# Will this change to a Trainium2 kernel pass its check?

The kernel runs 3 model parts in a row (ditl, santa, persimmon) on the 8 cores of one Trainium2 chip. It is written with Tile and Bass and kept as a source tree under src/, which a build step joins into one file. The check builds it, runs it in the instruction-level simulator with the race detector on, and compares the outputs with a reference. The source before the change passes.

## The change

~~~diff
--- a/src/ditl/layer.py
+++ b/src/ditl/layer.py
@@ -11,6 +11,7 @@
         (nc.sync, nc.scalar)[i % 2].dma_start(out=m.x[p : p + n, :], in_=rows)
     weights.q(env)
     weights.k(env)
+    weights.v(env, (0,))
 def vectors(env):
     pack = columns.Pack(env.ditl.rows)
     for name in ("b_mod", "b_q", "b_k", "b_up"):
@@ -34,8 +35,7 @@
         pack.turn(nc, env.arena.bank(7), c.ident)
         pack.out(nc, m.bmod[:], "b_mod", "b_up")
         qkv.prepare(env, m)
-        env.stream.hold()
-        weights.v(env)
+        weights.v(env, (1,))
         weights.mod(env, 1)
         mod.columns(env, m, 0, 1)
         ln.scale_first(env, m, turned)
--- a/src/ditl/mod.py
+++ b/src/ditl/mod.py
@@ -33,8 +33,6 @@
     with section(env, f"a_columns{part}", which) as s:
         for i in range(n):
             last = nc.tensor.matmul(ps[:, i : i + 1], z[:, i * 128 : (i + 1) * 128], c.ones[0:8, 0:1], start=True, stop=True)
-        if part == 0:
-            env.stream.go(nc.tensor)
         nc.vector.wait_ge(s.pe.sem, s.pe.up(last))
         k = s.dve.up(nc.vector.tensor_tensor(out=m.cols[:, first : first + n], in0=ps[:, 0:n], in1=m.bmod[:, first : first + n], op=ADD))
         nc.vector.wait_ge(s.dve.sem, k)
--- a/src/ditl/weights.py
+++ b/src/ditl/weights.py
@@ -9,8 +9,8 @@
     rows(env, "q", (2, 3), js)
 def k(env, js=None):
     rows(env, "k", (4, 5), js)
-def v(env):
-    rows(env, "v", (6, 7))
+def v(env, js):
+    rows(env, "v", (6, 7), js)
 def out(env):
     rows(env, "o", (8, 9))
 def up(env, js):
~~~

## Review

The diff drops env.stream.hold() in src/ditl/layer.py and env.stream.go in src/ditl/mod.py, and loads v in two halves, the first one earlier. Where are hold, go and the weights.v calls used across src/?

~~~text
$ grep -rnE 'stream\b|weights\.(v|q|k|mod|out|up|down)\(|\.hold\(|\.go\(' src
src/ditl/layer.py:8:    weights.mod(env, 0)
src/ditl/layer.py:12:    weights.q(env)
src/ditl/layer.py:13:    weights.k(env)
src/ditl/layer.py:37:        env.stream.hold()
src/ditl/layer.py:38:        weights.v(env)
src/ditl/layer.py:39:        weights.mod(env, 1)
src/ditl/layer.py:56:        env.stream.hold()
src/ditl/layer.py:57:        weights.out(env)
src/ditl/layer.py:58:        weights.up(env, range(0, 8))
src/ditl/layer.py:73:    env.stream.hold()
src/ditl/layer.py:75:    weights.down(env, range(0, 2))
src/ditl/layer.py:78:    weights.down(env, range(2, 8))
src/ditl/mod.py:18:    nc, c, n, w = env.nc, env.consts, TILES[part], env.stream.get(f"a_mod{part}")
src/ditl/mod.py:37:            env.stream.go(nc.tensor)
src/ditl/attention.py:15:                env.stream.go(nc.tensor)
src/ditl/weights.py:4:    env.stream.load(f"a_mod{part}", [128, cols.stop - cols.start], lambda t: [(t[:], env.ins["ditl_w_mod"][:, cols])], slot=part)
src/ditl/weights.py:7:        env.stream.load(f"a_{name}{j}", [128, 4, 1024], lambda t, j=j: [(t[:], tiled(env.ins[f"ditl_w_{name}"], 4 * j, 4))], slot=slots[j])
src/ditl/weights.py:19:        env.stream.load(f"a_up{j}", [128, 8, 512], lambda t, part=part: [(t[:], tiled(env.ins["ditl_w_up"], 0, 8, part))], slot=(10, 11, 0, 1, 2, 3, 4, 5)[j])
src/ditl/ffn.py:11:            ps, w = a.bank(4 + j % 4), env.stream.get(f"a_up{j}")
src/ditl/ffn.py:32:            w = env.stream.get(f"a_down{k // 4}")
src/ditl/qkv.py:14:    ws = [env.stream.get(f"a_{name}{j}") for j in range(2)]
src/ditl/qkv.py:37:    ws = [env.stream.get(f"a_v{j}") for j in range(2)]
src/ditl/out.py:15:    ws = [env.stream.get(f"a_o{j}") for j in range(2)]
src/ditl/out.py:24:                env.stream.go(nc.tensor)
src/main.py:5:from src.common.stream import Stream
src/main.py:22:        env.stream = Stream(env)
src/common/env.py:7:        self.stream = self.consts = self.pid = None
src/santa/layer.py:15:    weights.out(env, range(4))
src/santa/layer.py:27:        env.stream.hold()
src/santa/layer.py:28:        weights.out(env, range(4, 8))
src/santa/layer.py:29:        weights.up(env, (0, 1))
src/santa/layer.py:32:        env.stream.hold()
src/santa/layer.py:33:        weights.up(env, (2, 3))
src/santa/layer.py:65:    tc, m, stream = env.tc, env.santa, env.stream
src/santa/layer.py:66:    stream.hold()
src/santa/layer.py:67:    weights.down(env)
src/santa/layer.py:72:            stream.pause()
src/santa/layer.py:78:            stream.pause()
src/santa/layer.py:86:    tc, m, c, stream = env.tc, env.santa, env.persimmon, env.stream
src/santa/layer.py:89:        stream.pause()
(71 lines in all)
~~~

The grep shows hold at src/ditl/layer.py lines 37, 56 and 73, go at mod.py line 37, attention.py line 15 and out.py line 24, and Stream imported from src/common/stream.py. It did not show the definitions. What do hold, go, load and get in that file do?

~~~text
$ cat -n src/common/stream.py | sed -n '1,70p'
1	from src.common.types import BF16, KB
2	SLOT = 8 * KB
3	SLOTS = 12
4	RING = 104 * KB
5	CACHE = 80 * KB
6	class Stream:
7	    def __init__(self, env):
8	        self.env, self.loads = env, {}
9	        self.sems = [env.tc.alloc_semaphore(f"slot{i}") for i in range(SLOTS + 3)]
10	        self.gate, self.held, self.opened, self.passed = env.tc.alloc_semaphore("gate"), 0, 0, 0
11	        self.paused = env.tc.alloc_semaphore("paused")
12	    def hold(self):
13	        self.held += 1
14	    def pause(self):
15	        self.held += 1
16	        self.passed = self.held
17	        with self.env.tc.tile_critical(name="pause", done={(self.paused, 1): []}):
18	            self.env.nc.sync.wait_ge(self.gate, self.held)
19	            self.env.nc.sync.nop().then_inc(self.paused, 1)
20	    def go(self, engine):
21	        self.opened += 1
22	        engine.nop().then_inc(self.gate, 1)
23	    def load(self, name, shape, srcs, slot):
24	        at = RING + slot * SLOT if slot < SLOTS else CACHE + (slot - SLOTS) * SLOT
25	        t = self.env.arena.place(f"w_{name}", shape, BF16, at)
26	        parts, done, sem = srcs(t), {}, self.sems[slot]
27	        with self.env.tc.tile_critical(name=f"load_{name}", done=done):
28	            if self.passed < self.held:
29	                self.passed = self.held
30	                self.env.nc.sync.wait_ge(self.gate, self.held)
31	            for view, src in parts:
32	                self.env.nc.sync.dma_start(out=view, in_=src).then_inc(sem, 16)
33	            done[(sem, 16 * len(parts))] = [t[:]]
34	        self.loads[name] = t
35	        return t
36	    def get(self, name):
37	        return self.loads[name]
~~~

stream.py lines 12 to 32 show that hold raises a target, load makes nc.sync wait for it once, and go increments gate; load places a tile at RING plus slot times SLOT for slots below 12, and from CACHE on for the others, with a per-slot semaphore. What is the order of loads, holds and compute in src/ditl/layer.py, and what surrounds both hunks?

~~~text
$ cat -n src/ditl/layer.py | sed -n '1,80p'
1	from src.common import columns, consts, exchange, tokens, warm
2	from src.common.types import ACT, ALL
3	from src.ditl import attention, ffn, ln, mod, out, plan, qkv, weights
4	from src.santa import weights as santa_weights
5	def start(env):
6	    nc, m = env.nc, env.ditl
7	    nc.scalar.preload_act_table(ACT.Tanh)
8	    weights.mod(env, 0)
9	    mod.load(env, m)
10	    for i, (p, n, rows) in enumerate(tokens.own_rows(env.ins["ditl_x"], env.pid)):
11	        (nc.sync, nc.scalar)[i % 2].dma_start(out=m.x[p : p + n, :], in_=rows)
12	    weights.q(env)
13	    weights.k(env)
14	def vectors(env):
15	    pack = columns.Pack(env.ditl.rows)
16	    for name in ("b_mod", "b_q", "b_k", "b_up"):
17	        pack.load(env.nc.gpsimd, name, env.ins["ditl_" + name])
18	    qkv.load(env, env.ditl)
19	    return pack
20	def attention_half(env):
21	    nc, tc = env.nc, env.tc
22	    m = env.ditl = env.arena.table("a", plan.TABLE)
23	    nc.vector.memset(m.v[:], 1.0)
24	    landing = [m.z0[:], m.z1[:], m.q[0:64, 0], m.q[64:128, 1], m.k[0:64, 0], m.k[64:128, 1], m.v[:, :, :, 0:64], m.mixes[:]]
25	    with tc.collective(replica_groups=ALL, shared_outs=landing, sems=6) as cc:
26	        start(env)
27	        c = consts.build(env)
28	        pack = vectors(env)
29	        mod.silu(env, m)
30	        mod.compute(env, m, 0, 1)
31	        exchange.gather(cc, 0, m.z0[:], m.part0[:], "R i f -> S R (i f)")
32	        turned = ln.first(env, m)
33	        consts.build_rest(env)
34	        pack.turn(nc, env.arena.bank(7), c.ident)
35	        pack.out(nc, m.bmod[:], "b_mod", "b_up")
36	        qkv.prepare(env, m)
37	        env.stream.hold()
38	        weights.v(env)
39	        weights.mod(env, 1)
40	        mod.columns(env, m, 0, 1)
41	        ln.scale_first(env, m, turned)
42	        consts.build_sums(env)
43	        warm.up(env, 5, 7)
44	        for i, (name, own, dst) in enumerate((("q", m.qo, m.q), ("k", m.ko, m.k))):
45	            qkv.turned(env, m, name, own, 48 + 8 * i, i)
46	            for h in range(2):
47	                rows, last = slice(64 * h, 64 * h + 64), h == 1
48	                if i == 0:
49	                    exchange.scatter(cc, 1, dst[rows, h], own[rows].rearrange("p s (g i) -> p s g i", g=2), "R p S g i -> S p g R i", wait=last, acquire=dst[:])
50	                else:
51	                    exchange.scatter(cc, 2, dst[rows, h], own[rows], "R p S t -> S p R t", wait=last, acquire=dst[:])
52	        qkv.values(env, m)
53	        exchange.scatter(cc, 3, m.v[:, :, :, 0:64], m.vo[:].rearrange("p s (h f) -> p s h f", h=2), "R p S h f -> S p R h f", acquire=m.v[:])
54	        mod.compute(env, m, 1, 1)
55	        exchange.gather(cc, 4, m.z1[:], m.part1[:], "R i f -> S R (i f)")
56	        env.stream.hold()
57	        weights.out(env)
58	        weights.up(env, range(0, 8))
59	        mod.load_gates(env, m)
60	        warm.up(env, 8, 7)
61	        attention.run(env, m)
62	        for g, mix in enumerate((m.mix0, m.mix1)):
63	            exchange.scatter(cc, 5, m.mixes[:, :, g, :], mix[:], "R p (S i) -> S p R i", wait=g == 1, acquire=m.mixes[:])
64	        mod.columns(env, m, 1, 1)
65	        mod.gate(env, m, 0, 0)
66	        warm.up(env, 8, 7)
67	def feed_forward_half(env, load_next):
68	    m = env.ditl
69	    out.run(env, m)
70	    mod.gate(env, m, 1, 0)
71	    warm.up(env, 5, 7)
72	    out.norm_second(env, m)
73	    env.stream.hold()
74	    santa_weights.projections(env)
75	    weights.down(env, range(0, 2))
76	    load_next(env)
77	    ffn.up(env, m)
78	    weights.down(env, range(2, 8))
79	    ffn.down(env, m)
80	def finish(env, cc, slot):
~~~

layer.py lines 12 to 39 show v0 would now load right after k, and v1 where v loaded before, without the hold; line 22 places plan.TABLE. Slots 6 and 7 of the ring begin at 152 KB and 160 KB (RING 104 KB plus 6 or 7 times 8 KB). Which tiles in src/ditl/plan.py lie there?

~~~text
$ cat -n src/ditl/plan.py | sed -n '1,60p'
1	from src.common.types import BF16, F32, KB
2	A = 4 * KB
3	TABLE = {
4	    "x": ([128, 1024], BF16, A),
5	    "x1": ([128, 1024], F32, A + 2 * KB),
6	    "xn": ([128, 1024], BF16, A + 6 * KB),
7	    "work": ([128, 64], F32, A + 8 * KB),
8	    "own": ([128, 32], F32, A + 8 * KB + 256),
9	    "cond": ([1, 128], BF16, A + 40 * KB),
10	    "th": ([1, 128], F32, A + 41 * KB),
11	    "srow": ([1, 128], BF16, A + 42 * KB),
12	    "sc": ([128, 1], BF16, A + 8 * KB + 448),
13	    "cols": ([128, 48], F32, A + 8 * KB + 480),
14	    "bmod": ([128, 96], F32, A + 8 * KB + 672),
15	    "rows": ([96, 128], BF16, A + 9 * KB + 32),
16	    "part0": ([16, 128], BF16, A + 9 * KB + 288),
17	    "part1": ([32, 128], BF16, A + 9 * KB + 544),
18	    "y": ([128, 1024], BF16, A + 10 * KB),
19	    "pt": ([128, 2, 8, 512], BF16, A + 12 * KB),
20	    "hid": ([128, 32, 128], BF16, A + 28 * KB),
21	    "h": ([128, 8, 128], BF16, A + 28 * KB),
22	    "qo": ([128, 8, 128], BF16, A + 30 * KB),
23	    "ko": ([128, 8, 128], BF16, A + 32 * KB),
24	    "vo": ([128, 8, 128], BF16, A + 34 * KB),
25	    "brow": ([128, 1024], BF16, A + 76 * KB),
26	    "q": ([128, 2, 2, 8, 64], BF16, A + 44 * KB),
27	    "k": ([128, 2, 8, 128], BF16, A + 48 * KB),
28	    "v": ([128, 8, 2, 65], BF16, A + 52 * KB),
29	    "mw": ([128, 4, 128], BF16, A + 54 * KB + 256),
30	    "mixq": ([128, 8, 128], BF16, A + 55 * KB + 256),
31	    "rec": ([128, 4, 4], F32, A + 57 * KB + 256),
32	    "mix0": ([128, 512], BF16, A + 58 * KB),
33	    "mix1": ([128, 512], BF16, A + 59 * KB),
34	    "mixes": ([128, 8, 2, 64], BF16, A + 60 * KB),
35	    "h2": ([128, 8, 128], BF16, A + 62 * KB),
36	    "gate0": ([128, 1024], F32, A + 68 * KB),
37	    "gate1": ([128, 1024], F32, A + 72 * KB),
38	    "tmp": ([128, 1024], F32, A + 80 * KB),
39	    "z0": ([8, 2048], BF16, A + 84 * KB),
40	    "z1": ([8, 4096], BF16, A + 88 * KB),
41	    "bgate": ([1, 2, 1024], BF16, A + 96 * KB),
42	}
~~~

plan.py lines 2 to 41 put the highest tile, bgate, at 100 KB with 4 KB, so it ends at 104 KB where RING begins: no TABLE tile reaches slots 6 or 7. The count of gate remains. Under what condition does src/ditl/attention.py, which the first grep showed calling go at line 15, open it?

~~~text
$ cat -n src/ditl/attention.py | sed -n '1,60p'
1	from src.ditl.pipeline import Pipeline, Unit
2	from src.common.section import section
3	from src.common.types import AX, BF16, MUL
4	from src.ditl import config as cfg
5	def unit(env, m, g, h):
6	    nc, c, index = env.nc, env.consts, 2 * g + h
7	    lo, free = 64 * h, 64 - 64 * h
8	    queries = m.q[:, h, g].rearrange("p r i -> p (r i)")
9	    keys = m.k[:, h].rearrange("p r t -> p (r t)")
10	    def score(i):
11	        def f(pair, b):
12	            q = queries[:, i * 128 : (i + 1) * 128]
13	            last = nc.tensor.matmul(pair[:, b, :], q, keys[:, b * 512 : (b + 1) * 512], start=True, stop=True)
14	            if index + i + b == 0:
15	                env.stream.go(nc.tensor)
16	            return last
17	        return f
18	    def maxima(i):
19	        return lambda pair: (pair.rearrange("p b f -> p (b f)"), m.mw[:, index, free + i : free + i + 1])
20	    def key(j):
21	        def f(bank):
22	            last = nc.tensor.matmul(bank, keys[:, j * 128 : (j + 1) * 128], queries, start=True, stop=True)
23	            return last, bank, m.pt[:, index % 2, j, :]
24	        return f
25	    def turn(t):
26	        return nc.tensor.transpose(t, m.mw[:, index, :], c.ident[:])
27	    def shift(t):
28	        out = queries[free : free + 64].rearrange("p (b f) -> p b f", b=4)
29	        src = t[free : free + 64].unsqueeze(1).broadcast_to([64, 4, 128])
30	        return nc.vector.tensor_tensor(out=out, in0=src, in1=c.blocks[free : free + 64], op=MUL)
31	    def weigh(j, bank):
32	        for i in range(4):
33	            last = nc.tensor.matmul(bank[:, 65 * i : 65 * i + 65], m.pt[:, index % 2, j, i * 128 : (i + 1) * 128], m.v[:, j, h, :],
34	                                    start=j == 0 and i == 0, stop=j == 7, skip_group_check=True)
35	        return last
36	    def norm(s, bank):
37	        out = bank[:, 0:260].rearrange("p (t f) -> p t f", t=4)
38	        rec = m.rec[:, index, :]
39	        n = s.dve.up(nc.vector.reciprocal(rec, out[:, :, 64]))
40	        nc.vector.wait_ge(s.dve.sem, n)
41	        s.dve.up(nc.vector.tensor_tensor(out=m.mixq[:, 4 * g : 4 * g + 4, lo : lo + 64], in0=out[:, :, 0:64],
42	                                         in1=rec.unsqueeze(2).broadcast_to([128, 4, 64]), op=MUL))
43	    def after(s, bank, n):
44	        t, mix = bank.bitcast(BF16)[:, 0:512], (m.mix0, m.mix1)[g]
45	        nc.tensor.wait_ge(s.dve.sem, n)
46	        for i in range(4):
47	            last = nc.tensor.transpose(t[:, i * 128 : (i + 1) * 128], m.mixq[:, 4 * g + i, :], c.ident[:])
48	        nc.scalar.wait_ge(s.pe.sem, s.pe.up(last))
49	        s.act.up(nc.scalar.copy(mix[:], t))
50	        s.free(s.act, mix)
51	    return Unit([score(i) for i in range(4)], [maxima(i) for i in range(4)], turn, shift, [key(j) for j in range(8)], weigh, norm, after if h else None)
52	def run(env, m):
53	    c = env.consts
54	    with section(env, "a_attention") as s:
55	        Pipeline(env, s, cfg.SCALE).run([unit(env, m, g, h) for g in range(2) for h in range(2)])
56	        s.free(s.pe, m.q, m.k, m.v, m.pt, m.mw, m.mixq, c.ident, *env.arena.banks(*range(8)))
57	        s.free(s.dve, m.q, m.mw, m.rec, m.mixq, c.blocks, *env.arena.banks(*range(8)))
58	        s.free(s.act, m.pt, *env.arena.banks(*range(8)))
~~~

attention.py line 15 opens gate once, when index, i and b are all zero (line 14), so the count stays paired: one hold and one go left together. Still open: who else owns bytes of slots 6 and 7 early, and any fixed count on gate. Which lines in src/ place tiles, name RING, or use gate, held, passed or opened?

~~~text
$ grep -rnE '\.place\(|\.table\(|RING|CACHE|\.gate\b|\.held|\.passed|\.opened|slot=|attention_half|def place|def table' src
src/ditl/layer.py:20:def attention_half(env):
src/ditl/layer.py:22:    m = env.ditl = env.arena.table("a", plan.TABLE)
src/ditl/layer.py:65:        mod.gate(env, m, 0, 0)
src/ditl/layer.py:70:    mod.gate(env, m, 1, 0)
src/ditl/weights.py:4:    env.stream.load(f"a_mod{part}", [128, cols.stop - cols.start], lambda t: [(t[:], env.ins["ditl_w_mod"][:, cols])], slot=part)
src/ditl/weights.py:7:        env.stream.load(f"a_{name}{j}", [128, 4, 1024], lambda t, j=j: [(t[:], tiled(env.ins[f"ditl_w_{name}"], 4 * j, 4))], slot=slots[j])
src/ditl/weights.py:19:        env.stream.load(f"a_up{j}", [128, 8, 512], lambda t, part=part: [(t[:], tiled(env.ins["ditl_w_up"], 0, 8, part))], slot=(10, 11, 0, 1, 2, 3, 4, 5)[j])
src/schedule.py:5:    ditl.attention_half(env)
src/schedule.py:8:    santa.attention_half(env)
src/common/norm.py:18:def places(env, first, n):
src/common/arena.py:12:    def place(self, name, shape, dtype, at):
src/common/arena.py:18:    def table(self, layer, rows):
src/common/arena.py:21:            setattr(out, name, self.place(f"{layer}_{name}", shape, dtype, at))
src/common/stream.py:4:RING = 104 * KB
src/common/stream.py:5:CACHE = 80 * KB
src/common/stream.py:10:        self.gate, self.held, self.opened, self.passed = env.tc.alloc_semaphore("gate"), 0, 0, 0
src/common/stream.py:13:        self.held += 1
src/common/stream.py:15:        self.held += 1
src/common/stream.py:16:        self.passed = self.held
src/common/stream.py:18:            self.env.nc.sync.wait_ge(self.gate, self.held)
src/common/stream.py:21:        self.opened += 1
src/common/stream.py:22:        engine.nop().then_inc(self.gate, 1)
src/common/stream.py:24:        at = RING + slot * SLOT if slot < SLOTS else CACHE + (slot - SLOTS) * SLOT
src/common/stream.py:25:        t = self.env.arena.place(f"w_{name}", shape, BF16, at)
src/common/stream.py:28:            if self.passed < self.held:
src/common/stream.py:29:                self.passed = self.held
src/common/stream.py:30:                self.env.nc.sync.wait_ge(self.gate, self.held)
src/common/consts.py:23:    nc, c = env.nc, env.arena.table("const", TABLE)
src/santa/layer.py:8:    env.santa = env.arena.table("b", plan.TABLE)
src/santa/layer.py:16:def attention_half(env):
src/santa/weights.py:4:    load("b_kv", [128, 2, 2, 8, 128], lambda t: [(t[:, i], ins[n].rearrange("(h p k) c -> p h k c", **shape)) for i, n in enumerate(("santa_w_k", "santa_w_v"))], slot=8)
src/santa/weights.py:5:    load("b_q", [128, 2, 8, 256], lambda t: [(t[:], ins["santa_w_q"].rearrange("(h p k) c -> p h k c", **shape))], slot=9)
src/santa/weights.py:8:        env.stream.load(f"b_o{j}", [128, 2, 2048], lambda t, j=j: [(t[:], tiled(env.ins["santa_w_o"], 2 * j, 2))], slot=4 + j)
src/santa/weights.py:11:        env.stream.load(f"b_up{j}", [128, 4, 1024], lambda t, j=j: [(t[:], tiled(env.ins["santa_w_up"], 4 * j, 4))], slot=j)
src/santa/weights.py:14:        env.stream.load(f"b_down{j}", [128, 2, 2048], lambda t, j=j: [(t[:], tiled(env.ins["santa_w_down"], 2 * j, 2))], slot=4 + j)
src/persimmon/layer.py:5:    m = env.persimmon = env.arena.table("c", plan.TABLE)
src/persimmon/layer.py:33:    turns.place(env, m)
src/persimmon/weights.py:4:        env.stream.load(f"c_k{j}", [128, 8, 512], lambda t, j=j: [(t[:], w[:, 8 * j : 8 * j + 8, :])], slot=12 + j)
src/persimmon/weights.py:8:        env.stream.load(f"c_v{j}", [128, 8, 512], lambda t, j=j: [(t[:], w[:, 8 * j : 8 * j + 8, :])], slot=8 + j)
src/persimmon/weights.py:11:    env.stream.load(f"c_w{n}", [128, 16, 256], lambda t: [(t[:], env.ins[f"persimmon_w_{n}"].rearrange("(p k) c -> p k c", k=16))], slot=9 + i)
(43 lines in all)
~~~

The grep shows gate waited on in stream.py lines 18 and 30 and raised in line 22, with relative counts and no fixed number; arena.py line 12 defines place. Which bytes does place give slots 6 and 7?

~~~text
$ cat -n src/common/arena.py | sed -n '1,50p'
1	from src.common.types import F32, KB, P
2	SLAB = 207 * KB
3	BANK = 512
4	class Arena:
5	    def __init__(self, nc, stack):
6	        self.nc = nc
7	        self.base = -(-nc.sbuf_base // 32) * 32
8	        self.slab = stack.enter_context(nc.sbuf_tensor("slab", [P, SLAB // 4], F32))
9	        assert nc.sbuf_base == self.base + SLAB
10	        pairs = [nc.alloc_psum_tensor(f"pair{i}", [P, 2, BANK], F32) for i in range(2)]
11	        self.psum = [pairs[0], pairs[0], pairs[1], pairs[1], *(nc.alloc_psum_tensor(f"bank{i}", [P, 1, BANK], F32) for i in range(4, 8))]
12	    def place(self, name, shape, dtype, at):
13	        size = 4 if dtype == F32 else 2
14	        for d in shape[1:]:
15	            size *= d
16	        assert at % 32 == 0 and at + size <= SLAB, (name, at, size)
17	        return self.nc.alloc_sbuf_tensor_at(name, list(shape), dtype, offset=self.base + at)
18	    def table(self, layer, rows):
19	        out = Table()
20	        for name, (shape, dtype, at) in rows.items():
21	            setattr(out, name, self.place(f"{layer}_{name}", shape, dtype, at))
22	        return out
23	    def bank(self, i, n=1):
24	        return self.psum[i][:, :, :] if n == 2 else self.psum[i][:, i % 2 if i < 4 else 0, :]
25	    def banks(self, *which):
26	        return list({id(self.psum[i]): self.psum[i] for i in which}.values())
27	class Table:
28	    pass
~~~

layer.py lines 14 and 38 of the changed file pass (0,) and (1,) to weights.v, and the grep showed weights.py line 7 indexing slots[j]. How does rows in src/ditl/weights.py turn js into names, slots and semaphores, so that both a_v0 and a_v1 are loaded once?

~~~text
$ cat -n src/ditl/weights.py | sed -n '1,26p'
1	from src.common.weights import tiled
2	def mod(env, part):
3	    cols = (slice(0, 2048), slice(2048, 6144))[part]
4	    env.stream.load(f"a_mod{part}", [128, cols.stop - cols.start], lambda t: [(t[:], env.ins["ditl_w_mod"][:, cols])], slot=part)
5	def rows(env, name, slots, js=None):
6	    for j in js if js is not None else range(len(slots)):
7	        env.stream.load(f"a_{name}{j}", [128, 4, 1024], lambda t, j=j: [(t[:], tiled(env.ins[f"ditl_w_{name}"], 4 * j, 4))], slot=slots[j])
8	def q(env, js=None):
9	    rows(env, "q", (2, 3), js)
10	def k(env, js=None):
11	    rows(env, "k", (4, 5), js)
12	def v(env):
13	    rows(env, "v", (6, 7))
14	def out(env):
15	    rows(env, "o", (8, 9))
16	def up(env, js):
17	    for j in js:
18	        part = (512 * j, 512 * j + 512)
19	        env.stream.load(f"a_up{j}", [128, 8, 512], lambda t, part=part: [(t[:], tiled(env.ins["ditl_w_up"], 0, 8, part))], slot=(10, 11, 0, 1, 2, 3, 4, 5)[j])
20	def down(env, js):
21	    rows(env, "down", (6, 7, 10, 11, 0, 1, 2, 3), js)
~~~

arena.py line 17 places bytes at a fixed offset; weights.py lines 6 and 7 load a_v0 into slot 6 and a_v1 into slot 7 once each under the change. Still open: const tiles in the ring, and what runs on nc.sync. Which consts offsets, columns calls and sync users does src/common hold?

~~~text
$ grep -rnE 'common/consts.py:|F32, [A-Z0-9]|KB \+|BF16, [0-9C]|nc\.sync|columns\(env|engines? ?=|\bsync\b' src/common
src/common/arena.py:1:from src.common.types import F32, KB, P
src/common/stream.py:18:            self.env.nc.sync.wait_ge(self.gate, self.held)
src/common/stream.py:19:            self.env.nc.sync.nop().then_inc(self.paused, 1)
src/common/stream.py:30:                self.env.nc.sync.wait_ge(self.gate, self.held)
src/common/stream.py:32:                self.env.nc.sync.dma_start(out=view, in_=src).then_inc(sem, 16)
src/common/consts.py:2:from src.common.types import ADD, AX, BF16, F32, KB, P, POW
src/common/consts.py:4:    "ident": ([P, P], BF16, 0),
src/common/consts.py:5:    "ones": ([P, P], BF16, 256),
src/common/consts.py:6:    "blocks": ([P, 4, P], BF16, 512),
src/common/consts.py:7:    "causal": ([P, P], BF16, 1536),
src/common/consts.py:8:    "causal_t": ([P, P], BF16, 1792),
src/common/consts.py:9:    "ident32": ([P, P], F32, 2048),
src/common/consts.py:10:    "ones32": ([P, P], F32, 2560),
src/common/consts.py:11:    "minus_half": ([P, 1], F32, 3072),
src/common/consts.py:12:    "sixteen": ([P, 16], F32, 3104),
src/common/consts.py:13:    "fold": ([P, 3, 48], BF16, 3168),
src/common/consts.py:14:    "eight": ([P, 8], F32, 3456),
src/common/consts.py:15:    "first8": ([P, 8], BF16, 3488),
src/common/consts.py:16:    "stack": ([P, 64], BF16, 3520),
src/common/consts.py:17:    "pairs": ([48, 24], F32, 3648),
src/common/consts.py:18:    "unused": ([P, 1], F32, 3776),
src/common/consts.py:19:    "parity": ([48, 2], F32, 3744),
~~~

consts.py lines 4 to 19 keep the constants below 4 KB, so they miss the ring; in src/common the sync users are in stream.py. Left open: the other sync instructions in src/ditl ahead of or behind the gate wait, and the calls of columns. Which lines there use sync or columns?

~~~text
$ grep -rnE 'sync|dma_start|columns\(|def run|section\(env|wait_ge\(.*stream|a_v|free\(s?\.?pe|s\.free\(' src/ditl
src/ditl/layer.py:11:        (nc.sync, nc.scalar)[i % 2].dma_start(out=m.x[p : p + n, :], in_=rows)
src/ditl/layer.py:40:        mod.columns(env, m, 0, 1)
src/ditl/layer.py:64:        mod.columns(env, m, 1, 1)
src/ditl/layer.py:88:            env.nc.sync.dma_start(out=rows.rearrange("i r f -> r i f"), in_=env.y0_all[:, p : p + n, :])
src/ditl/mod.py:6:    env.nc.scalar.dma_start(out=m.cond[:], in_=env.ins["ditl_cond"][:, :])
src/ditl/mod.py:9:        env.nc.sync.dma_start(out=m.bgate[:, g, :], in_=env.ins["ditl_b_mod"][first : first + 1024].unsqueeze(0))
src/ditl/mod.py:20:    with section(env, f"a_mod{part}", which) as s:
src/ditl/mod.py:28:        s.free(s.pe, w, m.sc, m.own, c.ident32, *env.arena.banks(0))
src/ditl/mod.py:29:        s.free(s.dve, m.own, rows, *env.arena.banks(0))
src/ditl/mod.py:30:def columns(env, m, part, which):
src/ditl/mod.py:33:    with section(env, f"a_columns{part}", which) as s:
src/ditl/mod.py:43:        s.free(s.pe, z, c.ones, *env.arena.banks(0))
src/ditl/mod.py:44:        s.free(s.dve, m.cols, m.bmod, *env.arena.banks(0))
src/ditl/mod.py:48:    with section(env, f"a_gate{g}", which) as s:
src/ditl/mod.py:55:        s.free(s.pe, m.z1, m.bgate, c.ones, *a.banks(4, 5))
src/ditl/mod.py:56:        s.free(s.act, out, *a.banks(4, 5))
src/ditl/ln.py:20:    with section(env, "a_ln1") as s:
src/ditl/ln.py:24:        s.free(s.dve, m.x, m.xn, m.work, c.minus_half)
src/ditl/ln.py:25:        s.free(s.pe, c.ident, m.xn, *env.arena.banks(2))
src/ditl/ln.py:26:        s.free(s.pool, m.work, c.minus_half)
src/ditl/ln.py:29:    with section(env, "a_ln1b") as s:
src/ditl/ln.py:31:        s.free(s.dve, m.h, m.cols, *env.arena.banks(2))
src/ditl/ln.py:32:        s.free(s.act, m.h, m.cols, *env.arena.banks(2))
src/ditl/attention.py:50:        s.free(s.act, mix)
src/ditl/attention.py:52:def run(env, m):
src/ditl/attention.py:54:    with section(env, "a_attention") as s:
src/ditl/attention.py:56:        s.free(s.pe, m.q, m.k, m.v, m.pt, m.mw, m.mixq, c.ident, *env.arena.banks(*range(8)))
src/ditl/attention.py:57:        s.free(s.dve, m.q, m.mw, m.rec, m.mixq, c.blocks, *env.arena.banks(*range(8)))
src/ditl/attention.py:58:        s.free(s.act, m.pt, *env.arena.banks(*range(8)))
src/ditl/ffn.py:8:    with section(env, "a_up") as s:
src/ditl/ffn.py:18:            s.free(s.pe, w)
src/ditl/ffn.py:23:        s.free(s.pe, m.h2, *a.banks(4, 5, 6, 7))
src/ditl/ffn.py:24:        s.free(s.act, m.hid, m.bmod, *a.banks(4, 5, 6, 7))
src/ditl/ffn.py:28:    with section(env, "a_down", 1) as s:
src/ditl/ffn.py:37:                s.free(s.pe, w)
src/ditl/ffn.py:40:        s.free(s.pe, m.hid, m.brow, c.ones, *a.banks(0, 1))
src/ditl/ffn.py:41:        s.free(s.dve, m.tmp, m.x1, m.gate1, m.y, *a.banks(0, 1))
src/ditl/qkv.py:16:    with section(env, f"a_{name}", which) as s:
src/ditl/qkv.py:32:        s.free(s.pe, m.h, *ws, *a.banks(*banks))
src/ditl/qkv.py:33:        s.free(s.dve, out, m.bmod, *a.banks(banks[0]))
(56 lines in all)
~~~

In src/ditl, sync also carries x rows (layer.py line 11), bgate (mod.py line 9) and line 88 of layer.py; columns is called at lines 40 and 64, so part 0 once there. Still open: how do the readers of a_v0 and a_v1 in qkv.py start and release them without a gate?

~~~text
$ cat -n src/ditl/qkv.py | sed -n '1,58p'
1	from src.common import bias
2	from src.common.section import section
3	from src.common.types import ACT, ADD
4	def load(env, m):
5	    bias.load(env.nc.gpsimd, m.brow, [env.ins[name][:] for name in ("ditl_b_v", "ditl_b_o", "ditl_b_down")])
6	def prepare(env, m):
7	    nc = env.nc
8	    for h, lo in ((0, 64), (1, 0)):
9	        nc.vector.memset(m.q[lo : lo + 64, h], 0.0)
10	        nc.vector.memset(m.k[lo : lo + 64, h], 1.0)
11	    nc.vector.memset(m.mw[:], 0.0)
12	def turned(env, m, name, out, first, which):
13	    nc, a = env.nc, env.arena
14	    ws = [env.stream.get(f"a_{name}{j}") for j in range(2)]
15	    banks = (0, 1) if name == "q" else (4, 5)
16	    with section(env, f"a_{name}", which) as s:
17	        for half, b in enumerate(banks):
18	            ps = a.bank(b)
19	            for i in range(4):
20	                for k in range(8):
21	                    w = ws[k // 4][:, k % 4, (4 * half + i) * 128 : (4 * half + i + 1) * 128]
22	                    last = nc.tensor.matmul(ps[:, i * 128 : (i + 1) * 128], w, m.h[:, k, :], start=k == 0, stop=k == 7)
23	            n, pairs = s.pe.up(last), slice(4 * half, 4 * half + 4)
24	            col = m.bmod[:, first + 4 * half : first + 4 * half + 4]
25	            if half == 0:
26	                nc.vector.wait_ge(s.pe.sem, n)
27	                s.dve.up(nc.vector.tensor_tensor(out=out[:, pairs, :], in0=ps.rearrange("p (s t) -> p s t", s=4), in1=col.unsqueeze(2).broadcast_to([128, 4, 128]), op=ADD))
28	            else:
29	                nc.scalar.wait_ge(s.pe.sem, n)
30	                for i in range(4):
31	                    s.act.up(nc.scalar.activation(out[:, 4 + i, :], ps[:, i * 128 : (i + 1) * 128], ACT.Identity, bias=col[:, i : i + 1]))
32	        s.free(s.pe, m.h, *ws, *a.banks(*banks))
33	        s.free(s.dve, out, m.bmod, *a.banks(banks[0]))
34	        s.free(s.act, out, m.bmod, *a.banks(banks[1]))
35	def values(env, m):
36	    nc, a, c = env.nc, env.arena, env.consts
37	    ws = [env.stream.get(f"a_v{j}") for j in range(2)]
38	    with section(env, "a_v") as s:
39	        for half in range(2):
40	            ps, cols = a.bank(6 + half), slice(512 * half, 512 * half + 512)
41	            bias.start(nc, ps, c.ones, m.brow, 0, cols)
42	            for k in range(8):
43	                last = nc.tensor.matmul(ps, m.h[:, k, :], ws[k // 4][:, k % 4, cols], start=False, stop=k == 7)
44	            eng, up, copy = ((nc.vector, s.dve, nc.vector.tensor_copy), (nc.scalar, s.act, nc.scalar.copy))[half]
45	            eng.wait_ge(s.pe.sem, s.pe.up(last))
46	            up.up(copy(m.vo[:, 4 * half : 4 * half + 4, :].rearrange("p s f -> p (s f)"), ps))
47	        s.free(s.pe, m.h, m.brow, c.ones, *ws, *a.banks(6, 7))
48	        s.free(s.dve, m.vo, *a.banks(6))
49	        s.free(s.act, m.vo, *a.banks(7))
~~~

qkv.py lines 37 to 47 show values taking a_v0 and a_v1 through section a_v and freeing both there, with no use of gate. Still open is whether the gathers and scatters that attention needs put instructions on nc.sync behind the gate wait. Which engines does src/common/exchange.py use?

~~~text
$ cat -n src/common/exchange.py | sed -n '1,60p'
1	from contextlib import contextmanager
2	from concourse import mybir
3	from concourse.replica_groups import get_cc_xor_peer_info
4	from src.common.types import CORES
5	class Due:
6	    total = {}
7	def _land(cc, slot, inc, wait, acquire, sources=()):
8	    key = (id(cc), slot)
9	    Due.total[key] = Due.total.get(key, 0) + inc
10	    if wait:
11	        cc.wait_inc(cc.sems[slot], Due.total.pop(key), acquire=[acquire], acquire_for_writing=list(sources))
12	def gather(cc, slot, dst, src, pattern, wait=True, acquire=None):
13	    inc = cc.remote_dma_broadcast_einops(dst, src, remote_sem=cc.sems[slot], repeat=pattern)
14	    _land(cc, slot, inc, wait, dst if acquire is None else acquire)
15	def scatter(cc, slot, dst, src, pattern, wait=True, acquire=None, **sizes):
16	    inc = cc.remote_dma_broadcast_einops(dst, src, remote_sem=cc.sems[slot], rearrange=pattern, sizes=sizes or None)
17	    _land(cc, slot, inc, wait, dst if acquire is None else acquire)
18	def to_core_0(env, cc, slot, dst, src, whole):
19	    for arm in env.tc.SwitchCoreId([mybir.EngineType.Pool], n=128):
20	        rank = arm.logical % CORES
21	        peers = [get_cc_xor_peer_info(arm.logical - rank + r, r, node_id_4=arm.node_id_4) for r in range(CORES)]
22	        to = peers[rank]
23	        cc.remote_dma(dst[rank], src, remote_sem=cc.sems[slot], pid=to.peer_pid, routing_id=to.peer_routing_id, dma_engine_mask=to.peer_dma_mask)
24	        if rank == 0:
25	            cc.wait_inc(cc.sems[slot], sum(p.peer_dma_mask.bit_count() for p in peers), acquire=[whole])
26	def from_core_7(env, cc, slot, dst, src):
27	    for arm in env.tc.SwitchCoreId([mybir.EngineType.Pool], n=128):
28	        rank = arm.logical % CORES
29	        peers = [get_cc_xor_peer_info(arm.logical - rank + 7, 7 ^ r, node_id_4=arm.node_id_4) for r in range(CORES)]
30	        for r, to in enumerate(peers if rank == 7 else ()):
31	            cc.remote_dma(dst, src(r), remote_sem=cc.sems[slot], pid=to.peer_pid, routing_id=to.peer_routing_id, dma_engine_mask=to.peer_dma_mask)
32	        cc.wait_inc(cc.sems[slot], peers[rank].peer_dma_mask.bit_count(), acquire=[dst])
33	@contextmanager
34	def on_core_0(env):
35	    with env.tc.If(env.pid == 0):
36	        yield
~~~

exchange.py lines 12 to 17 send through cc and name no engine there; lines 19 and 27 name Pool only for switch arms, so whether the ditl gathers use nc.sync was not shown and stays open. Does the changed kernel pass the check?

## Verdict

1. The change loads a_v0 right after k, loads a_v1 before mod1, and removes the hold at layer.py line 37 with the go at mod.py line 37.
2. Gate count: previously the v load waited for 1 and the out load for 2. Now line 56 sets held to 1, and attention.py line 15 opens the gate once, at the first score. hold and go drop by one each, and stream.py lines 13, 18, 21 and 30 count relatively, so later targets and opens shift alike. Columns part 0 is called at layer.py line 40.
3. Memory: a_v0 and a_v1 lie at 152 and 160 KB, 8 KB each. plan.py ends with bgate at 104 KB and consts.py stays under 4 KB; q and k use slots 2 to 5, mod 0 and 1. schedule.py line 5 calls attention_half before santa's.
4. Readers: stream.py lines 25 and 26 give each load a tile of its own and the semaphore of its slot; qkv.py lines 37 to 47 read both tiles and free them. Each part loads once.
5. Weightiest risk: deadlock, if sync waits at the out load ahead of something attention needs. v, mod1 and x come earlier in program order; bgate is read by mod.gate, called after attention. Whether collectives or the scheduler put sync work behind the gate was not read: open, weighed as unlikely, since the old out load stood there with a target of 2, reached by the same go in attention.
Likely outcome: passes.

Forecast: passes.

## The check

~~~text
tile_stack_ditl_santa_persimmon.py: 50 modules, 1748 lines
Relative error of output 0 in the simulator: 2.339e-03
Relative error of output 1 in the simulator: 4.615e-03
Relative error of output 2 in the simulator: 4.877e-03
1 passed
~~~

## What the pass rests on

The changed kernel passed, with errors from 2.339e-03 to 4.877e-03; why was not shown. The paired removal of hold and go in the gate count is the choice to test. Which lines in lib/concourse/tile.py describe tile_critical, and how raw waits inside it are treated at build?

~~~text
$ grep -rnE 'def tile_critical|critical|deadlock' lib/concourse/tile.py
(library or docs, not printed)
~~~

The gate count is raised in src/ditl/out.py at line 24 and in attention.py at line 15, as the first grep showed. If a hold were left without its go, the next open would decide what sync waits for. Where in out.py does go stand against the reads of a_o0 and a_o1?

~~~text
$ cat -n src/ditl/out.py | sed -n '1,40p'
1	from src.common import bias, norm
2	from src.common.section import section
3	from src.common.types import ADD, MUL
4	from src.ditl import ln
5	def residual(env, m, s, out, x, nb, bank, gate):
6	    nc, cols = env.nc, slice(nb * 512, nb * 512 + 512)
7	    nc.vector.wait_ge(s.pe.sem, s.pe.n)
8	    n = s.dve.up(nc.vector.tensor_tensor(out=m.tmp[:, cols], in0=bank, in1=gate[:, cols], op=MUL))
9	    nc.vector.wait_ge(s.dve.sem, n)
10	    n = s.dve.up(nc.vector.tensor_tensor(out=out[:, cols], in0=m.tmp[:, cols], in1=x[:, cols], op=ADD))
11	    nc.vector.wait_ge(s.dve.sem, n)
12	    return n
13	def run(env, m):
14	    nc, a, c = env.nc, env.arena, env.consts
15	    ws = [env.stream.get(f"a_o{j}") for j in range(2)]
16	    with section(env, "a_out", 1) as s:
17	        for nb in range(2):
18	            cols = slice(nb * 512, (nb + 1) * 512)
19	            bias.start(nc, a.bank(nb), c.ones, m.brow, 1, cols)
20	            for r in range(8):
21	                last = nc.tensor.matmul(a.bank(nb), m.mixes[:, r].rearrange("p g i -> p (g i)"), ws[r // 4][:, r % 4, cols], start=False, stop=r == 7)
22	            s.pe.up(last)
23	            if nb == 0:
24	                env.stream.go(nc.tensor)
25	            residual(env, m, s, m.x1, m.x, nb, a.bank(nb), m.gate0)
26	            norm.stats(nc, s, m.x1[:, cols], m.work, nb)
27	        s.free(s.pe, *ws, m.mixes, m.brow, c.ones, *a.banks(0))
28	        s.free(s.dve, m.tmp, m.x, m.x1, m.gate0, m.work, *a.banks(0))
29	def norm_second(env, m):
30	    c, a = env.consts, env.arena
31	    with section(env, "a_ln2", 1) as s:
32	        ln.second(env, m, s)
33	        s.free(s.pe, m.xn, c.ident, *a.banks(2))
34	        s.free(s.dve, m.x1, m.xn, m.work, m.cols, m.h2, *a.banks(2))
35	        s.free(s.act, m.h2, m.cols, *a.banks(2, 3))
36	        s.free(s.pool, m.work, c.minus_half)
~~~

qkv.py line 38 and attention.py line 54 both wrap their work in section, imported from src/common/section.py. Does section make each block one unit?

~~~text
$ cat -n src/common/section.py | sed -n '1,50p'
1	from contextlib import contextmanager
2	ENGINES = ("pe", "act", "dve", "pool", "sp")
3	class Count:
4	    def __init__(self, sem):
5	        self.sem, self.n = sem, 0
6	    def up(self, inst, by=1):
7	        inst.then_inc(self.sem, by)
8	        self.n += by
9	        return self.n
10	class Section:
11	    def __init__(self, sems, done):
12	        self.done = done
13	        for name, sem in zip(ENGINES, sems):
14	            setattr(self, name, Count(sem))
15	    def free(self, count, *tensors, at=None):
16	        self.done.setdefault((count.sem, count.n if at is None else at), []).extend(t[:] for t in tensors)
17	@contextmanager
18	def section(env, name, which=0):
19	    done = {}
20	    s = Section(env.sems[which], done)
21	    with env.tc.tile_critical(name=name, done=done):
22	        yield s
23	        for e in ENGINES:
24	            c = getattr(s, e)
25	            if c.n:
26	                done.setdefault((c.sem, c.n), [])
~~~

The result showed section opening one tile_critical at section.py line 21, and out.py line 24 calling go after matmuls that read a_o0 and a_o1; the tile.py matches did not settle how the build treats raw waits. Where does a run end if the hold of layer.py line 37 returns while its go in columns stays away?

The change removes hold together with its go, so the gate target still matches an open that can be reached. A hold put back alone sets the target to 1 before a_v1 is loaded. The first remaining open is attention.py line 15, within attention, which reads m.v, filled by the scatter of vo, which qkv.values computes from a_v1. The load of a_v1 would wait on nc.sync for gate, and values on the tensor engine likely for slot7: a circle, so the run should deadlock.

~~~diff
--- a/src/ditl/layer.py
+++ b/src/ditl/layer.py
@@ -35,6 +35,7 @@
         pack.turn(nc, env.arena.bank(7), c.ident)
         pack.out(nc, m.bmod[:], "b_mod", "b_up")
         qkv.prepare(env, m)
+        env.stream.hold()
         weights.v(env, (1,))
         weights.mod(env, 1)
         mod.columns(env, m, 0, 1)
~~~

Likely a deadlock of the run on the 8 cores: sync should wait for gate at 1 before the a_v1 load, and the tensor engine in a_v for slot7; the build likely succeeds, and no outputs should be compared.

~~~text
tile_stack_ditl_santa_persimmon.py: 50 modules, 1749 lines
E   concourse.bass_interp.DeadlockException: Deadlock detected!
Core 1 deadlocked waiting for Sem126 (gate), sem=0 is_ge 1 in I-294
Core 1 deadlocked waiting for Sem101 (pe0), sem=5 is_ge 6 in I-524
Core 1 deadlocked waiting for Sem101 (pe0), sem=5 is_ge 7 in I-13134
Core 1 deadlocked waiting for Sem118 (slot7), sem=0 is_ge 16 in I-520
Core 1 deadlocked waiting for Sem102 (act0), sem=7 is_ge 8 in I-13163
(cores stuck: [0, 1, 2, 3, 4, 5, 6, 7]; every core's waits and its program are in check.log)
1 failed
~~~

## Why

The change drops one hold (src/ditl/layer.py) and one go (src/ditl/mod.py) together, so no gate wait precedes a_v0 or a_v1. The hold before weights.out then targets 1, reached by the go at the first score in src/ditl/attention.py; that score reads m.q and m.k. The changed kernel passed. With the hold alone put back, a_v1 had to wait for that go, and the run deadlocked: on core 1 gate stood at 0 of 1 and slot7, a_v1's semaphore, at 0 of 16. Attention is called after values and reads m.v, which values feeds; the runs do not isolate which of the two kept the go back. In these runs ditl's gate worked where the awaited go did not need the gated load, and deadlocked where a_v1 waited for a go in attention, downstream of values.

Read before the verdict: src/common/stream.py:1-70, src/ditl/layer.py:1-80, src/ditl/plan.py:1-60, src/ditl/attention.py:1-60, src/common/arena.py:1-50, src/ditl/weights.py:1-26, src/ditl/qkv.py:1-58, src/common/exchange.py:1-60.
